# Will this change to a Trainium2 kernel pass its check?

The kernel runs 3 model parts in a row (wavlm, owsm, tinymoe) on the 8 cores of one Trainium2 chip. It is written with Tile and Bass and kept as a source tree under src/, which a build step joins into one file. The check builds it, runs it in the instruction-level simulator with the race detector on, and compares the outputs with a reference. The source before the change passes.

## The change

~~~diff
--- a/src/schedule.py
+++ b/src/schedule.py
@@ -50,18 +50,21 @@
     x1 = oproj.run(e, w, begun, got)
     e.stage("ffn")
     owsm_loads.attention_output(e, e.ow)
+    owsm_loads.local_output(e, e.ow)
+    e.tm = tinymoe_loads.small(e)
+    tinymoe_loads.keys(e, e.tm)
+    tinymoe_loads.rest(e, e.tm)
     hT = ffn.up(e, w, x1)
     e.stage("down")
-    owsm_loads.local_output(e, e.ow)
     fold.table(e, e.ow)
-    fold.gains(e, e.ow)
     e.ow.bias = e.ow.bias.spread()
     y0 = ffn.down(e, w, x1, hT)
     e.stage("hand")
+    handover.to_owsm(e, y0, port, slots)
     folds = fold.products(e, e.ow)
-    handover.to_owsm(e, y0, port, slots)
     fold.biases(e, e.ow, folds)
-    warm.run(e, 10, 0)
+    fold.gains(e, e.ow)
+    warm.run(e, 6, 0)
     return y0, slots
 def owsm(e, y0, slots):
     w = e.ow
@@ -78,7 +81,6 @@
     e.stream.hold(port.arrival)
     owsm_loads.up(e, w)
     owsm_loads.down(e, w)
-    e.tm = tinymoe_loads.small(e)
     prepare.masks(e, e.tm)
     acc = merge.begin(e, w, y0, OWSM)
     warm.run(e, 6, 1)
@@ -89,8 +91,6 @@
     turned = pair.turn(e, att, 3, "ow_att")
     pair.convolve(e, w, 0, turned, conv[0])
     e.stage("o_merge")
-    tinymoe_loads.keys(e, e.tm)
-    tinymoe_loads.rest(e, e.tm)
     tinymoe_loads.output(e, e.tm)
     y0all = e.tile([128, 8, 768], e.bf16, "wl_y0all", "t_out")
     x = e.tile([128, 8, 8, 16], e.bf16, "tm_xall", "t_qkv")
~~~

## Review

The change moves loads, folds and the hand-over inside src/schedule.py. Question: in which order does the old schedule call the first stages, and where do e.ow and the port first appear?

~~~text
$ cat -n src/schedule.py | sed -n '1,80p'
1	from contextlib import ExitStack
2	from concourse import mybir
3	from src.common import collect, constants, env, exchange, warm
4	from src.owsm import branches, fold, pair
5	from src.owsm import loads as owsm_loads
6	from src.owsm import merge, mlp, project
7	from src.tinymoe import attention as tinymoe_attention
8	from src.tinymoe import loads as tinymoe_loads
9	from src.tinymoe import output as tinymoe_output
10	from src.tinymoe import prepare
11	from src.tinymoe import qkv as tinymoe_qkv
12	from src.wavlm import attention as wavlm_attention
13	from src.wavlm import ffn, handover
14	from src.wavlm import loads as wavlm_loads
15	from src.wavlm import oproj
16	from src.wavlm import qkv as wavlm_qkv
17	from src.wavlm.config import LONG, OWSM
18	ENGINES = {getattr(mybir.EngineType, n) for n in ("PE", "Activation", "DVE", "Pool", "SP")}
19	def run(tc, ins, outs):
20	    with ExitStack() as stack:
21	        e = env.Env(tc, ins, outs, stack)
22	        stack.enter_context(tc.manual_schedule(engines=ENGINES))
23	        w = wavlm_loads.first(e)
24	        constants.build(e)
25	        y0, slots = wavlm(e, w)
26	        y1, x, port, parts = owsm(e, y0, slots)
27	        tinymoe(e, x, y1, port, parts)
28	def wavlm(e, w):
29	    warm.run(e, 12, 7)
30	    wavlm_loads.small(e, w)
31	    wavlm_loads.rows(e, w)
32	    got = {n: e.tile([p, 8, 64], e.bf16, f"wl_got{n}", "oproj") for n, p in (("A", 128), ("C", 64))}
33	    slots = e.tile([128, 8, 6, LONG], e.bf16, "ow_slots", "o_in")
34	    port = exchange.Port(e, "wavlm", [got["A"], got["C"], slots])
35	    wavlm_loads.up(e, w)
36	    wavlm_loads.down(e, w)
37	    e.stage("qkv")
38	    wavlm_qkv.turn_x(e, w)
39	    wavlm_qkv.biases(e, w)
40	    qkv = wavlm_qkv.project(e, w)
41	    e.stage("att")
42	    wavlm_attention.run(e, w, qkv, port, got)
43	    e.stage("oproj")
44	    e.stream.hold(port.arrival)
45	    e.ow = owsm_loads.small(e)
46	    w.table.turn(5)
47	    begun = oproj.begin(e, w)
48	    owsm_loads.inputs(e, e.ow)
49	    warm.run(e, 8, 6)
50	    x1 = oproj.run(e, w, begun, got)
51	    e.stage("ffn")
52	    owsm_loads.attention_output(e, e.ow)
53	    hT = ffn.up(e, w, x1)
54	    e.stage("down")
55	    owsm_loads.local_output(e, e.ow)
56	    fold.table(e, e.ow)
57	    fold.gains(e, e.ow)
58	    e.ow.bias = e.ow.bias.spread()
59	    y0 = ffn.down(e, w, x1, hT)
60	    e.stage("hand")
61	    folds = fold.products(e, e.ow)
62	    handover.to_owsm(e, y0, port, slots)
63	    fold.biases(e, e.ow, folds)
64	    warm.run(e, 10, 0)
65	    return y0, slots
66	def owsm(e, y0, slots):
67	    w = e.ow
68	    e.stage("o_in")
69	    raw = e.tile([48, 128], e.f32, "ow_rawall", "o_att")
70	    (*gated, mixed), conv = pair.receive(e)
71	    port = exchange.Port(e, "owsm", [raw, *gated, mixed])
72	    p = project.run(e, w, slots, port, raw)
73	    e.stream.hold(p.arrival)
74	    owsm_loads.merge(e, w)
75	    e.stage("o_att")
76	    branches.attention(e, w, p, branches.local(e, w, p, port, gated), port, mixed)
77	    e.stage("o_pair")
78	    e.stream.hold(port.arrival)
79	    owsm_loads.up(e, w)
80	    owsm_loads.down(e, w)
~~~

The schedule imports its loaders and the fold code from src/. Question: which files make up src/, so that the loaders, the fold code and the memory layout can be found?

~~~text
$ wc -l src/*
    1 src/NAME
  206 src/build.py
   38 src/common/arena.py
   24 src/common/collect.py
   21 src/common/constants.py
   15 src/common/env.py
   21 src/common/exchange.py
   20 src/common/linear.py
   18 src/common/norms.py
   16 src/common/shards.py
   76 src/common/softmax.py
   22 src/common/stream.py
   28 src/common/vectors.py
    4 src/common/warm.py
    6 src/main.py
   62 src/owsm/branches.py
    3 src/owsm/config.py
   40 src/owsm/fold.py
   58 src/owsm/loads.py
   44 src/owsm/merge.py
   53 src/owsm/mlp.py
   49 src/owsm/pair.py
   49 src/owsm/project.py
  126 src/schedule.py
   57 src/tinymoe/attention.py
    4 src/tinymoe/config.py
   28 src/tinymoe/loads.py
   17 src/tinymoe/output.py
   33 src/tinymoe/prepare.py
   37 src/tinymoe/qkv.py
   35 src/wavlm/attention.py
   11 src/wavlm/config.py
   39 src/wavlm/ffn.py
   23 src/wavlm/handover.py
   59 src/wavlm/loads.py
   47 src/wavlm/oproj.py
   61 src/wavlm/qkv.py
 1451 total
~~~

The change pulls e.tm and its keys and rest into stage ffn, and the listing showed src/common/arena.py with 38 lines. Question: how does the arena place a tile by stage and name?

~~~text
$ cat -n src/common/arena.py | sed -n '1,38p'
1	from concourse import mybir
2	STAGES = ("start", "qkv", "att", "oproj", "ffn", "down", "hand", "o_in", "o_att", "o_pair", "o_merge", "o_mlp", "o_out", "t_qkv", "t_att", "t_out")
3	TOP = "t_qkv"
4	LIMIT = 207 * 1024
5	STEP = 32
6	BANK = 2048
7	class Arena:
8	    def __init__(self, sbuf, psum):
9	        self.sbuf, self.psum, self.placed, self.now, self.count = sbuf, psum, [], 0, 0
10	    def stage(self, name):
11	        self.now = STAGES.index(name)
12	    def tile(self, shape, dtype, name, until=None):
13	        return self.rotating(shape, dtype, name, 1, until)()
14	    def rotating(self, shape, dtype, name, bufs, until=None):
15	        last = STAGES.index(until) if until else self.now
16	        assert last >= self.now, name
17	        size = mybir.dt.size(dtype)
18	        for n in shape[1:]:
19	            size *= n
20	        size = -(-size // STEP) * STEP
21	        at = self._fit(size * bufs, last, name)
22	        return lambda: self.sbuf.tile(shape, dtype, name=name, tag=f"{name}.{at}", bufs=bufs, offset=at)
23	    def bank(self, k, shape, dtype, name):
24	        self.count += 1
25	        return self.psum.tile(shape, dtype, name=name, tag=f"{name}.{self.count}", bufs=1, offset=k * BANK)
26	    def _fit(self, size, last, name):
27	        taken = sorted((a, a + n) for a, n, first, end, _ in self.placed if first <= last and end >= self.now)
28	        free, at = [], 0
29	        for a, b in taken + [(LIMIT, LIMIT)]:
30	            if a - at >= size:
31	                free.append((at, a))
32	            at = max(at, b)
33	        if not free:
34	            print("\n".join(f"{a:7d} {n:6d} {STAGES[f]}-{STAGES[l]} {nm}" for a, n, f, l, nm in sorted(self.placed) if f <= last and l >= self.now))
35	        assert free, f"{name}: {size} bytes do not fit at stage {STAGES[self.now]}"
36	        at = free[-1][1] - size if last >= STAGES.index(TOP) else free[0][0]
37	        self.placed.append((at, size, self.now, last, name))
38	        return at
~~~

The file listing showed src/tinymoe/loads.py with 28 lines. Question: which tiles do small, keys, rest and output allocate, and until which stage?

~~~text
$ cat -n src/tinymoe/loads.py | sed -n '1,28p'
1	from types import SimpleNamespace
2	from src.common import vectors
3	from src.tinymoe.config import B, CHUNKS, D, G, HD, KT
4	def cache(e, w, n, until):
5	    t = e.tile([128, B, CHUNKS, HD], e.bf16, "tm_" + n, until)
6	    src = e.ins[f"tinymoe_{n}_past"][:, 0, :, :].rearrange("b (p i) d -> p b (i d)", i=CHUNKS)
7	    e.load([(t, t[:].rearrange("p b i d -> p b (i d)"), src)], name="tm_" + n)
8	    setattr(w, n, t)
9	def small(e):
10	    w = SimpleNamespace()
11	    w.table = vectors.Table(e, "tm_table", "t_qkv")
12	    w.g = w.table.vector(e.ins["tinymoe_g_a"])
13	    pieces = w.table.loads()
14	    w.raw = e.tile([B, 2, 32], e.bf16, "tm_rope_raw", "t_qkv")
15	    for i, n in enumerate(("cos", "sin")):
16	        pieces.append((w.raw, w.raw[:, i, :], e.ins[f"tinymoe_{n}"][:, :].broadcast_to([B, 32])))
17	    e.load(pieces, name="tm_vectors")
18	    return w
19	def keys(e, w):
20	    cache(e, w, "k", "o_out")
21	def rest(e, w):
22	    w.qkv = e.tile([128, KT, 5 * HD], e.bf16, "tm_wqkv", "t_qkv")
23	    cols = (("q", 0, 192), ("k", 192, 256), ("v", 256, 320))
24	    e.load([(w.qkv, w.qkv[:, :, a:b], e.ins[f"tinymoe_w_{n}"][:, :].rearrange("(k p) c -> p k c", p=128)) for n, a, b in cols], name="tm_qkv")
25	    cache(e, w, "v", "t_att")
26	def output(e, w):
27	    w.o = e.tile([HD, G, D], e.bf16, "tm_wo", "t_out")
28	    e.load([(w.o, w.o[:], e.ins["tinymoe_w_o"][:, :].rearrange("(g d) n -> d g n", d=HD))], name="tm_o")
~~~

The listing showed src/owsm/fold.py with 40 lines, and the change moves fold.gains behind fold.products and fold.biases. Question: does gains write anything that products or biases read?

~~~text
$ cat -n src/owsm/fold.py | sed -n '1,40p'
1	from concourse import mybir
2	from src.common import linear
3	from src.owsm.config import SLOT
4	ALU = mybir.AluOpType
5	def table(e, w):
6	    w.table.turn(2)
7	    w.diag = e.tile([128, 2, 9, 128], e.bf16, "ow_diag", "o_att")
8	    for i in (0, 1):
9	        for j in range(9):
10	            e.nc.vector.tensor_scalar(w.diag[:, i, j, :], e.ident[:], w.table.col(w.taps[i], j), None, op0=ALU.mult)
11	def gains(e, w):
12	    t, w.folded = w.table, {}
13	    for n, g in (("u", w.g_g), ("q", w.g_a), ("k", w.g_a), ("v", w.g_a), ("gate", w.g_g)):
14	        plain = getattr(w, n)
15	        w.folded[n] = e.tile([128, plain.shape[1], plain.shape[2]], e.bf16, "ow_f" + n, "o_in")
16	        linear.scale_rows(e, w.folded[n], plain, t.f32[:, g], n in ("gate", "v"))
17	    centre = t.f32[:, w.mtaps[1]]
18	    e.nc.vector.tensor_scalar(centre, centre, 1.0, None, op0=ALU.add)
19	    w.inside = e.tile([1, SLOT], e.bf16, "ow_inside", "o_pair")
20	    e.nc.vector.tensor_copy(w.inside[:], w.inside32[:])
21	def products(e, w):
22	    t = w.table
23	    w.own.turn(5)
24	    b_a, b_g = t.bf16[:, w.b_a], t.bf16[:, w.b_g]
25	    acc, row = e.bank(3, [128, 4], e.f32, "fold"), e.bank(4, [1, 384], e.f32, "fold")
26	    linear.fold_row(e, row[:, :256], w.u, b_g)
27	    linear.fold_row(e, row[:, 256:], w.v, b_a)
28	    for i, n in enumerate("qk"):
29	        linear.fold_column(e, acc[:, i : i + 1], getattr(w, n), b_a)
30	    linear.fold_column(e, acc[:, 2:4], w.gate, b_g)
31	    return acc, row
32	def biases(e, w, folds):
33	    nc, t, (acc, row) = e.nc, w.table, folds
34	    w.fu, w.fv = e.tile([1, 256], e.bf16, "ow_fu", "o_in"), e.tile([1, 128], e.bf16, "ow_fv", "o_in")
35	    nc.vector.tensor_add(w.fu[:], row[:, :256], w.b_u[:])
36	    nc.vector.tensor_add(w.fv[:], row[:, 256:], w.b_v[:])
37	    w.fb = e.tile([128, 4], e.f32, "ow_fb", "o_att")
38	    nc.vector.tensor_add(w.fb[:, 0:2], acc[:, 0:2], t.f32[:, w.b_q.start : w.b_q.start + 2])
39	    nc.vector.tensor_add(w.fb[:, 2:4], acc[:, 2:4], w.own.f32[:])
40	    nc.vector.tensor_scalar(w.fb[:, 0:1], w.fb[:, 0:1], 0.125, None, op0=ALU.mult)
~~~

The listing showed src/owsm/loads.py with 58 lines. Question: what do attention_output and local_output load, and which tiles do they allocate?

~~~text
$ cat -n src/owsm/loads.py | sed -n '1,58p'
1	from types import SimpleNamespace
2	from concourse import bass
3	from src.common import linear, softmax, vectors
4	from src.owsm import pair
5	from src.owsm.config import D, HALF, HID, KT
6	part = lambda ap: ap.rearrange("(k p) n -> p k n", p=128)
7	def small(e):
8	    ins, w = e.ins, SimpleNamespace()
9	    c256 = e.pid * 256
10	    t = w.table = vectors.Table(e, "ow_table", "o_mlp")
11	    for n in ("b_a", "b_g", "g_a", "g_g", "g_m", "b_m", "g_s", "b_s", "b_q", "b_k"):
12	        setattr(w, n, t.vector(ins["owsm_" + n]))
13	    w.taps = [t.add(ins["owsm_taps"][:, 128 * i : 128 * i + 128], 9) for i in (0, 1)]
14	    w.mtaps = [t.add(ins["owsm_merge_taps"][j : j + 1, :].rearrange("o (t p) -> (o t) p", p=128), 16) for j in range(3)]
15	    pieces, late = t.loads(), []
16	    w.own = vectors.Table(e, "ow_own", "o_in")
17	    w.b_gate = w.own.vector(ins["owsm_b_in"][bass.ds(c256, 256)])
18	    late += w.own.loads()
19	    for n, until in (("b_o", "o_pair"), ("b_out", "o_pair"), ("b_merge", "o_merge"), ("b_mup", "o_mlp"), ("b_mdown", "o_mlp"), ("b_v", "o_in")):
20	        setattr(w, n, linear.row(e, "ow_" + n, until, pieces, ins["owsm_" + n]))
21	    w.b_u = linear.row(e, "ow_bu", "o_in", late, ins["owsm_b_in"][bass.ds(c256 + HID, 256)])
22	    inside = pair.inside(e)
23	    late.append(inside)
24	    w.inside32 = inside[0]
25	    e.load(late, name="ow_late")
26	    e.load(pieces, e.nc.scalar, "ow_vectors")
27	    return w
28	def inputs(e, w):
29	    ins, c256 = e.ins, e.pid * 256
30	    for name, src in (("u", ins["owsm_w_in"][:, bass.ds(c256 + HID, 256)]), ("gate", ins["owsm_w_in"][:, bass.ds(c256, 256)])):
31	        matrix(e, w, name, part(src), KT, 256, "hand")
32	    for n in "qkv":
33	        matrix(e, w, n, part(ins[f"owsm_w_{n}"][:, :]), KT, 128, "hand")
34	    w.bias = softmax.Toeplitz(e, "ow_bias", ins["owsm_pos_bias"][:, :], 0, 640, "o_att", e.nc.sync)
35	def attention_output(e, w):
36	    w.o = blocks(e, "o", e.ins["owsm_w_o"], 8, D, 8, "o_pair")
37	def local_output(e, w):
38	    w.out = blocks(e, "out", e.ins["owsm_w_out"], 16, D, 8, "o_pair")
39	def merge(e, w):
40	    w.merge = blocks(e, "merge", e.ins["owsm_w_merge"], 16, D, 8, "o_merge")
41	def up(e, w):
42	    w.mup = blocks(e, "mup", e.ins["owsm_w_mup"], KT, D, 2, "o_mlp")
43	def down(e, w):
44	    w.mdown = blocks(e, "mdown", e.ins["owsm_w_mdown"], 16, D, 4, "o_mlp")
45	def blocks(e, name, src, k, n, step, until):
46	    src = part(src[:, :])
47	    out = [[] for _ in range(src.shape[2] // HALF)]
48	    for c in range(0, src.shape[2], n):
49	        for i in range(0, k, step):
50	            t = e.tile([128, step, n], e.bf16, f"ow_{name}{c}.{i}", until)
51	            e.load([(t, t[:], src[:, i : i + step, c : c + n])], name="ow_" + name)
52	            for b in range(n // HALF):
53	                out[c // HALF + b] += [t[:, j, HALF * b : HALF * b + HALF] for j in range(step)]
54	    return out
55	def matrix(e, w, name, src, k, n, until):
56	    t = e.tile([128, k, n], e.bf16, "ow_" + name, until)
57	    e.load([(t, t[:], src)], name="ow_" + name)
58	    setattr(w, name, t)
~~~

The listing showed src/wavlm/handover.py with 23 lines, and the change puts it before fold.products. Question: which engines and PSUM tiles does the hand-over use?

~~~text
$ cat -n src/wavlm/handover.py | sed -n '1,23p'
1	from src.common import norms
2	from src.wavlm.config import D, KT, LONG, OWSM, row_pieces
3	def store(e, y0, every):
4	    for row, n, pos in row_pieces(0):
5	        e.nc.sync.dma_start(out=e.outs[0][pos : pos + n, :], in_=y0[row : row + n, :])
6	        dst = e.outs[0][pos + n : pos + 8 * n, :].rearrange("(r p) c -> p r c", p=n)
7	        e.nc.sync.dma_start(out=dst, in_=every[row : row + n, 1:, :])
8	def to_owsm(e, y0, port, every):
9	    nc = e.nc
10	    raw = e.tile([128, 4, 6], e.f32, "wl_raw3")
11	    for i in range(3):
12	        nc.vector.bn_stats(raw[OWSM, i, :], y0[OWSM, 256 * i : 256 * i + 256])
13	        if i == 0:
14	            nc.vector.tensor_copy(raw[OWSM, 3, :], raw[OWSM, 0, :])
15	    st = norms.aggregate(e, raw[OWSM].rearrange("p i s -> p (i s)"), 1e-5, "wl_st3", OWSM)
16	    n = e.tile([128, D], e.bf16, "wl_n3")
17	    norms.center(e, n[OWSM, :], y0[OWSM, :], st, OWSM)
18	    mine = e.tile([128, KT, LONG], e.bf16, "wl_nT")
19	    turned = e.bank(7, [128, KT, LONG], e.bf16, "turned")
20	    for k in range(KT):
21	        nc.tensor.transpose(turned[:, k, :], n[OWSM, 128 * k : 128 * k + 128], e.ident[OWSM, OWSM])
22	    nc.vector.tensor_copy(mine[:], turned[:])
23	    port.gather(every, mine[:].rearrange("p k t -> p (k t)"), "R p c -> S p R c", every[:].rearrange("p r k t -> p r (k t)"))
~~~

handover.py takes bank 7 and gathers into the slots, and fold.products takes banks 3, 4 and 5. Question: which semaphores does Port.gather use, and what is its arrival?

~~~text
$ cat -n src/common/exchange.py | sed -n '1,21p'
1	CHIP = [list(range(8))]
2	class Port:
3	    def __init__(self, e, name, outs):
4	        self.e, self.outs, self.at = e, outs, 0
5	        self.context = e.tc.collective(replica_groups=CHIP, shared_outs=[o[:] for o in outs], sems=len(outs), stream=name)
6	        self.cc = self.context.__enter__()
7	    def gather(self, out, mine, pattern, view=None, block=False):
8	        self._send(out, mine, view, block, repeat=pattern)
9	    def scatter(self, out, parts, pattern, view=None):
10	        self._send(out, parts, view, False, rearrange=pattern)
11	    def take(self):
12	        self.at += 1
13	        return self.cc.sems[self.at - 1]
14	    def close(self):
15	        self.context.__exit__(None, None, None)
16	    def _send(self, out, src, view, block, **how):
17	        sem = self.take()
18	        inc = self.cc.remote_dma_broadcast_einops(out[:] if view is None else view, src, remote_sem=sem, **how)
19	        self.arrival = self.cc.wait_inc(sem, inc, acquire=[out[:]], block_collective=block)
20	        if self.at == len(self.outs):
21	            self.close()
~~~

arena.py showed that placement is by stage interval, first fit from below, or from the top for tiles that last to t_qkv or later. Question: which tiles does the stage start place in src/wavlm/loads.py, and until when?

~~~text
$ cat -n src/wavlm/loads.py | sed -n '1,59p'
1	from types import SimpleNamespace
2	from concourse import bass
3	from src.common import linear, softmax, vectors
4	from src.wavlm.config import D, HALF, HID, HT, KT, N, row_pieces
5	def first(e):
6	    ins, w, act = e.ins, SimpleNamespace(), e.nc.scalar
7	    w.x = [e.tile([128, D], e.bf16, f"wl_x{t}", "qkv") for t in range(4)]
8	    at = (e.pid % 2) * N
9	    src = {n: ins[f"wavlm_w_{n}"][:, :].rearrange("(k p) c -> p k c", p=128) for n in "qkv"}
10	    w.q, w.k, w.v = (e.tile([128, KT, 192], e.bf16, "wl_w" + n, "att") for n in "qkv")
11	    for t in range(4):
12	        e.load([(w.x[t], w.x[t][:], ins["wavlm_x"][bass.ds(at + 128 * t, 128), :])], name="x")
13	    for n in "qkv":
14	        t = getattr(w, n)
15	        e.load([(t, t[:], src[n])], name="w" + n)
16	    table = softmax.Toeplitz(e, "wl_bias", ins["wavlm_pos_bias"][:, :], 512, 896, "att", act)
17	    w.b_heads = e.tile([6, 64], e.bf16, "wl_bheads", "qkv")
18	    pieces = [(w.b_heads, w.b_heads[3 * i : 3 * i + 3, :], ins[f"wavlm_b_{n}"][:].rearrange("(h d) -> h d", d=64)) for i, n in enumerate("qk")]
19	    w.b_v = linear.row(e, "wl_bv", "att", pieces, ins["wavlm_b_v"])
20	    e.load(pieces, act, "b")
21	    w.bias = table.spread()
22	    return w
23	def small(e, w):
24	    ins = e.ins
25	    w.table = vectors.Table(e, "wl_table", "ffn")
26	    w.ga, w.ba = w.table.vector(ins["wavlm_g_a"]), w.table.vector(ins["wavlm_b_a"])
27	    w.b_up = w.table.vector(ins["wavlm_b_up"])
28	    pieces = w.table.loads()
29	    w.b_o = linear.row(e, "wl_bo", "oproj", pieces, ins["wavlm_b_o"])
30	    w.g_a = linear.row(e, "wl_ga", "oproj", pieces, ins["wavlm_g_a"])
31	    w.b_res = linear.row(e, "wl_bres", "down", pieces, ins["wavlm_b_a"], ins["wavlm_b_down"])
32	    w.g_m = linear.row(e, "wl_gm", "down", pieces, ins["wavlm_g_m"])
33	    w.b_m = linear.row(e, "wl_bm", "down", pieces, ins["wavlm_b_m"])
34	    e.load(pieces, e.nc.scalar, "wl_vectors")
35	def rows(e, w):
36	    ins = e.ins
37	    w.xres = e.tile([128, D], e.bf16, "wl_xres", "oproj")
38	    e.load([(w.xres, w.xres[row : row + n, :], ins["wavlm_x"][bass.ds(pos, n), :]) for row, n, pos in row_pieces(e.pid)], name="xres")
39	    src = ins["wavlm_w_o"][:, :].rearrange("(f c) n -> c f n", c=192)
40	    w.oA = e.tile([128, 4, D], e.bf16, "wl_woA", "oproj")
41	    w.oC = e.tile([64, 4, D], e.bf16, "wl_woC", "oproj")
42	    e.load([(w.oA, w.oA[:], src[:128]), (w.oC, w.oC[:], src[128:])], name="wo")
43	def up(e, w):
44	    ins = e.ins
45	    src = ins["wavlm_w_up"][:, :].rearrange("(k p) n -> p k n", p=128)
46	    w.up = []
47	    for c in range(0, HID, 1024):
48	        t = e.tile([128, KT, 1024], e.bf16, f"wl_wup{c}", "ffn")
49	        e.load([(t, t[:], src[:, :, c : c + 1024])], name="wup")
50	        w.up += [t[:, :, a : a + 512] for a in (0, 512)]
51	def down(e, w):
52	    ins = e.ins
53	    src = ins["wavlm_w_down"][:, :].rearrange("(k p) n -> p k n", p=128)
54	    w.down = [[], []]
55	    for k in range(0, HT, 6):
56	        t = e.tile([128, 6, D], e.bf16, f"wl_wdown{k}", "down")
57	        e.load([(t, t[:], src[:, k : k + 6, :])], name="wdown")
58	        for i in range(2):
59	            w.down[i] += [t[:, j, HALF * i : HALF * i + HALF] for j in range(6)]
~~~

The schedule allocates tinymoe keys now before ffn.up. Question: which tiles and banks do ffn.up and ffn.down allocate?

~~~text
$ cat -n src/wavlm/ffn.py | sed -n '1,39p'
1	from concourse import mybir
2	from src.common import linear, norms
3	from src.wavlm.config import D, HALF, HT, KT
4	ACT, ALU = mybir.ActivationFunctionType, mybir.AluOpType
5	GROUP = 4
6	def up(e, w, x1):
7	    nc = e.nc
8	    hT = e.tile([128, HT, 128], e.bf16, "wl_hT", "down")
9	    for g in range(HT // GROUP):
10	        acc = e.bank(5 + g % 3, [128, GROUP, 128], e.f32, "acc")
11	        for i in range(GROUP):
12	            cols = slice(128 * i, 128 * i + 128)
13	            linear.chain(e, acc[:, i, :], [(w.up[g][:, k, cols], x1.x1T[:, k, :]) for k in range(KT)])
14	        for i in range(GROUP):
15	            m = GROUP * g + i
16	            nc.scalar.activation(hT[:, m, :], acc[:, i, :], ACT.Gelu_apprx_tanh, bias=w.table.col(w.b_up, m))
17	    return hT
18	def down(e, w, x1, hT):
19	    nc = e.nc
20	    h = e.tile([128, 2, HALF], e.f32, "wl_h2")
21	    raw = e.tile([128, 2, 6], e.f32, "wl_raw2")
22	    gain, bias = (e.bank(b, [128, 2, 512], e.f32, "gain") for b in (2, 4))
23	    for i in range(2):
24	        cols = slice(HALF * i, HALF * i + HALF)
25	        acc = e.bank(i, [128, HALF], e.f32, "acc")
26	        nc.tensor.matmul(acc[:], lhsT=e.ones[0:2, :128], rhs=w.b_res[:, cols], start=True, stop=False)
27	        linear.chain(e, acc[:], [(hT[:, m, :], w.down[i][m]) for m in range(HT)], start=False)
28	        nc.vector.tensor_add(h[:, i, :], acc[:], x1.res[:, cols])
29	        nc.vector.bn_stats(raw[:, i, :], h[:, i, :])
30	    for i in range(2):
31	        cols = slice(HALF * i, HALF * i + HALF)
32	        nc.tensor.matmul(gain[:, i, :HALF], lhsT=e.ones[0:1, :128], rhs=w.g_m[:, cols], start=True, stop=True)
33	        nc.tensor.matmul(bias[:, i, :HALF], lhsT=e.ones[0:1, :128], rhs=w.b_m[:, cols], start=True, stop=True)
34	    st = norms.aggregate(e, raw[:].rearrange("p i s -> p (i s)"), 1e-5, "wl_st2")
35	    y0 = e.tile([128, D], e.bf16, "wl_y0", "o_out")
36	    nc.vector.scalar_tensor_tensor(h[:], h[:], st[:, 0:1], gain[:, :, :HALF], op0=ALU.subtract, op1=ALU.mult)
37	    out = y0[:].rearrange("p (i c) -> p i c", i=2)
38	    nc.vector.scalar_tensor_tensor(out, h[:], st[:, 1:2], bias[:, :, :HALF], op0=ALU.mult, op1=ALU.add)
39	    return y0
~~~

The loaders gave most shapes in symbols, and Port showed that the wavlm port closes only after the slots are sent. Question: which numbers do the constants have, and where does any file of src/ assign D, KT, HID, B, CHUNKS, HD, G, HALF or SLOT?

~~~text
$ grep -rnE '^[A-Z][A-Z_0-9, ]* = ' src
src/tinymoe/config.py:1:B, D, KT, G, HD, PAST = 16, 1536, 12, 3, 64, 512
src/tinymoe/config.py:2:ROWS = B * G
src/tinymoe/config.py:3:CHUNKS = PAST // 128
src/tinymoe/config.py:4:PAIRS = B // 2
src/tinymoe/attention.py:3:ALU, ACT, AX = mybir.AluOpType, mybir.ActivationFunctionType, mybir.AxisListType
src/tinymoe/attention.py:4:CHUNK_AT = (0, 2, 1, 3)
src/tinymoe/prepare.py:4:ALU = mybir.AluOpType
src/tinymoe/qkv.py:5:ALU = mybir.AluOpType
src/wavlm/config.py:1:D, HID, N = 768, 3072, 512
src/wavlm/config.py:2:KT, HT = D // 128, HID // 128
src/wavlm/config.py:3:HALF = D // 2
src/wavlm/config.py:4:LONG, SHORT = 48, 16
src/wavlm/config.py:5:OWSM = slice(64, 64 + LONG)
src/wavlm/ffn.py:4:ACT, ALU = mybir.ActivationFunctionType, mybir.AluOpType
src/wavlm/ffn.py:5:GROUP = 4
src/wavlm/qkv.py:5:ACT, ALU = mybir.ActivationFunctionType, mybir.AluOpType
src/wavlm/oproj.py:5:ACT, ALU = mybir.ActivationFunctionType, mybir.AluOpType
src/schedule.py:18:ENGINES = {getattr(mybir.EngineType, n) for n in ("PE", "Activation", "DVE", "Pool", "SP")}
src/common/arena.py:2:STAGES = ("start", "qkv", "att", "oproj", "ffn", "down", "hand", "o_in", "o_att", "o_pair", "o_merge", "o_mlp", "o_out", "t_qkv", "t_att", "t_out")
src/common/arena.py:3:TOP = "t_qkv"
src/common/arena.py:4:LIMIT = 207 * 1024
src/common/arena.py:5:STEP = 32
src/common/arena.py:6:BANK = 2048
src/common/stream.py:2:RING = 24
src/common/constants.py:3:ALU = mybir.AluOpType
src/common/collect.py:4:ENGINES = 4
src/common/collect.py:5:CORES = 8
src/common/linear.py:2:ALU = mybir.AluOpType
src/common/exchange.py:1:CHIP = [list(range(8))]
src/common/softmax.py:2:ALU, ACT, AX = mybir.AluOpType, mybir.ActivationFunctionType, mybir.AxisListType
src/common/shards.py:1:ALL = ("core_a", "core_b", "hbm")
src/common/shards.py:2:QUARTER = ("core_a", "core_b")
src/common/norms.py:2:ALU = mybir.AluOpType
src/common/norms.py:3:ALL = slice(0, 128)
src/owsm/config.py:1:D, N, OWN, SLOT, KT = 1024, 384, 48, 64, 8
src/owsm/config.py:2:TOK = N // 128
src/owsm/config.py:3:HALF, HID = 512, 2048
src/owsm/mlp.py:4:ALU, ACT = mybir.AluOpType, mybir.ActivationFunctionType
src/owsm/mlp.py:5:TILES = [(q, h) for q in range(4) for h in (0, 1)]
src/owsm/project.py:5:ACT, ALU = mybir.ActivationFunctionType, mybir.AluOpType
(50 lines in all)
~~~

The config files gave tinymoe B=16, CHUNKS=4, HD=64 and KT=12. The constants are placed by constants.build, before any wavlm stage but after the first loads. Question: which constants are placed there, with which sizes and last stages?

~~~text
$ cat -n src/common/constants.py | sed -n '1,21p'
1	from concourse import mybir
2	from concourse.masks import make_identity
3	ALU = mybir.AluOpType
4	def build(e):
5	    nc = e.nc
6	    e.ones = e.tile([128, 512], e.bf16, "ones", "t_out")
7	    nc.vector.memset(e.ones[:], 1.0)
8	    e.ident = e.tile([128, 128], e.bf16, "ident", "t_out")
9	    make_identity(nc, e.ident[:])
10	    e.ident32 = e.tile([128, 128], e.f32, "ident32", "o_att")
11	    nc.vector.tensor_copy(e.ident32[:], e.ident[:])
12	    e.flip = diagonal(e, "flip", e.bf16, "o_att", [([[1, 128]], -127, 1)])
13	    e.swap = diagonal(e, "swap", e.f32, "o_mlp", [([[-1, 128]], 64, 1), ([[-1, 128]], -64, 1)])
14	    e.power = e.tile([128, 1], e.f32, "power", "t_out")
15	    nc.vector.memset(e.power[:], -0.5)
16	def diagonal(e, name, dtype, until, lines):
17	    t = e.tile([128, 128], dtype, name, until)
18	    e.nc.gpsimd.memset(t[:], 0.0)
19	    for pattern, base, step in lines:
20	        e.nc.gpsimd.affine_select(out=t[:], in_=t[:], compare_op=ALU.not_equal, fill=1.0, base=base, pattern=pattern, channel_multiplier=step)
21	    return t
~~~

Worked by arena rules: tm_k takes 28736-36928 and pushes wl_hT to 36928-43072 and wl_y0 likely to 43072-44608, over wl_gotA 42560-43584 and wl_gotC 43584-44608, shared outs of the wavlm port, still open. Whether a collective keeps its shared outs in use until it closes stays open. The old layout, worked by arena.py, speaks against it: ow_diag took 34880-39488, and the folded weight ow_fu behind it, at 39488-43584, lay on wl_gotA while the wavlm port was open. Question: does the changed kernel pass?

## Verdict

1. The change moves ow_out and the tinymoe table, keys, qkv and values into ffn, and puts the hand-over before the fold products, biases and gains.
2. Space: at ffn the ow_o and ow_out blocks take 142272-191424, tm_k takes 28736-36928, wl_hT 36928-43072, tm_wqkv 202592-210272 and tm_v 194400-202592. All fit.
3. Fold: products reads w.u, w.v, w.q, w.k, w.gate and the table's b_a and b_g columns, and biases reads the products and further biases; gains writes the folded weight tiles and ow_inside, and in the table it changes mtaps[1], which neither of the two reads. The plain weights live until hand, where gains now runs. Banks 3, 4 and 5 do not meet bank 7.
4. Heaviest risk: wl_hT, and likely wl_y0, cover wl_gotA and wl_gotC before the wavlm port closes in the hand-over. If the close were a use, this would deadlock. No line read settles it, but the old ow_fu already lay on wl_gotA at 42560-43584 before that close, and the old kernel passes. It likely comes out harmless.

Forecast: passes.

## The check

~~~text
tile_stack_wavlm_owsm_tinymoe.py: 35 modules, 1281 lines
Relative error of output 0 in the simulator: 3.497e-03
Relative error of output 1 in the simulator: 5.547e-03
Relative error of output 2 in the simulator: 6.084e-03
1 passed
~~~

## What the pass rests on

The check passed with three relative errors near 0.005, so the kernel passes; its output does not show why. tm_k is now placed at ffn and its transposes come in prepare.keys at o_out. Question: does the last stage o_out in src/tinymoe/loads.py line 20 keep its bytes free of tiles written in between?

The until value o_out in tinymoe/loads.py line 20 reserves bytes 28736-36928 for tm_k from ffn until prepare.keys transposes it at stage o_out. With until ffn, the arena gives the bytes away at down: ow_diag (4608 bytes) does not fit 20800-24128 and lands at 28736-33344. Its DVE writes in fold.table must then wait for the last use of tm_k, PE transposes traced far later, which by the written engine orders come after work that needs those same DVE writes. Tile's scheduler should find no possible order.

~~~diff
--- a/src/tinymoe/loads.py
+++ b/src/tinymoe/loads.py
@@ -17,7 +17,7 @@
     e.load(pieces, name="tm_vectors")
     return w
 def keys(e, w):
-    cache(e, w, "k", "o_out")
+    cache(e, w, "k", "ffn")
 def rest(e, w):
     w.qkv = e.tile([128, KT, 5 * HD], e.bf16, "tm_wqkv", "t_qkv")
     cols = (("q", 0, 192), ("k", 192, 256), ("v", 256, 320))
~~~

Likely a deadlock at the build: Tile's scheduler should report instructions or a tile slot waiting, with ow_diag likely named as waiting for the release of tm_k; the simulator should never run.

~~~text
tile_stack_wavlm_owsm_tinymoe.py: 35 modules, 1281 lines
E   concourse.bass_interp.DeadlockException: Deadlock detected!
E   Tile ow_diag_938 (needed by I-939, InstTensorScalarPtr from src/owsm/fold.py:10) is waiting for a slot of tag 'ow_diag.28736' of pool 'sb' (bufs=1); live tiles on the bytes of that tag's free slots: tm_k_740.
E   If tiles on the same bytes must be live at the same time, give one of them other bytes, for example with offset= or a larger ring window.
Core 0 deadlocked waiting for tile slot ow_diag_938 (space=SB, bytes=589824, tag=Some("ow_diag.28736_sb_95")) in I-939
(cores stuck: [0]; every core's waits and its program are in check.log)
1 failed
~~~

## Why

The change calls tinymoe_loads.keys in stage ffn instead of o_merge. Line 20 of src/tinymoe/loads.py gives tm_k the last stage o_out, so src/common/arena.py counts its bytes as taken through all the stages between. With ffn there instead, the build ended in a deadlock: ow_diag, written at src/owsm/fold.py line 10, waited for a slot at offset 28736, where tm_k was still live. That run bears out the reservation alone; no run isolates the moved hand-over, the fold order, or wl_hT on the bytes worked out for wl_gotA. In these runs the kernel held with tm_k reserved from the stage of its load through o_out, and the changed kernel failed at the build with that reservation ending at ffn.

Read before the verdict: src/schedule.py:1-80, src/common/arena.py:1-38, src/tinymoe/loads.py:1-28, src/owsm/fold.py:1-40, src/owsm/loads.py:1-58, src/wavlm/handover.py:1-23, src/common/exchange.py:1-21, src/wavlm/loads.py:1-59, src/wavlm/ffn.py:1-39, src/common/constants.py:1-21.
